# Will this change to a Trainium2 kernel pass its check?

The kernel runs 3 model parts in a row (pythia1b, helium, granmoe) on the 8 cores of one Trainium2 chip. It is written with Tile and Bass and kept as a source tree under src/, which a build step joins into one file. The check builds it, runs it in the instruction-level simulator with the race detector on, and compares the outputs with a reference. The source before the change passes.

## The change

~~~diff
--- a/src/common/exchange.py
+++ b/src/common/exchange.py
@@ -53,9 +53,9 @@
     return Mark(k.ports[name].arrived, k.ports[name].total, None)
 def sent(k, name):
     return Mark(k.ports[name].sent, k.ports[name].own, None)
-def signal(k, name, *after):
+def signal(k, name, buffers, *after):
     port = _open(k, name, after)
-    inst = k.pool.remote_sem_update_broadcast(port.arrived, port.sent)
+    inst = k.pool.remote_sem_update_broadcast(port.arrived, port.sent, release=[k.a[buffer] for buffer in buffers.split()])
     port.total = inst.ins.remote_sem_inc()
 def scatter(k, name, send, recv, *after):
     _send(k, name, recv, send, after, rearrange="R p S t -> S p R t")
--- a/src/granmoe/body.py
+++ b/src/granmoe/body.py
@@ -7,7 +7,7 @@
 from src.helium import finish as h_finish
 def decode(k):
     k.act.preload_act_table_set("natural_log_exp_and_others")
-    lane_1 = h_body.down_lane(k, 1, ("dve", "act", "act", "act", "dve", "act", "dve", "act"))
+    lane_1 = h_body.down_lane(k, 1, ("act",))
     lane_0 = h_finish.fold_on_dve(k, 0)
     squared = project.inputs(k, 6)
     take(lane_1, 2)
--- a/src/granmoe/prepare.py
+++ b/src/granmoe/prepare.py
@@ -46,6 +46,7 @@
         k.hold(on, *k.stream.marks("v_stage"))
         by_lane = k.a["v_past"][:, lane].rearrange("p (b e) -> p b e", b=SEQS)
         k.values_made += (k.done(engine, copy(by_lane[:, seqs], source[:, lane, seqs])),)
+        yield
 def _turned(k, w, outs):
     by_cos, by_sin = (k.a["f_tmp"][:, n, :].rearrange("p (d h e) -> p d h e", d=TILES, h=2) for n in range(2))
     k.hold(k.dve, k.now("dve"))
@@ -72,8 +73,8 @@
     k.hold(k.dve, k.loaded["g_wv"])
     yield from _gained(k, k.a["g_wv"], (k.a["f_v"], k.a["f_v"]))
 def cross_output(k):
-    k.hold(k.dve, k.loaded["g_wo"])
     for q in range(4):
         here, there = slice(32 * q, 32 * q + 32), slice(32 * (q ^ 2), 32 * (q ^ 2) + 32)
         k.output_crossed = k.done("dve", k.dve.tensor_copy(k.a["g_wo"][here, 1, :], k.a["g_wo"][there, 0, :]))
+        yield
 
--- a/src/granmoe/project.py
+++ b/src/granmoe/project.py
@@ -9,9 +9,10 @@
     k.pool.memset(k.a["g_x"], 0.0)
     k.cleared = k.settle("pool", k.pool.memset(k.a["g_mix"], 0.0))
 def keep_residual(k):
+    k.hold(k.pool, arrival(k, "y"))
     for j in range(2):
-        k.hold(k.pool, arrival(k, f"y{j}"))
-        k.kept[j] = k.done("pool", k.pool.tensor_copy(k.a["y_last"][:, j], k.a[f"recv_y{j}"][:, 0:4, HALF - SEQS :]))
+        last = k.a["recv_y"][:, 0:4, (j + 1) * HALF - SEQS : (j + 1) * HALF]
+        k.kept = k.done("pool", k.pool.tensor_copy(k.a["y_last"][:, j], last))
 def inputs(k, bank):
     k.bank(bank)
     out = k.a.f32(bank, P, TILES * SEQS)
--- a/src/helium/body.py
+++ b/src/helium/body.py
@@ -1,5 +1,7 @@
 from src.common import exchange
 from src.common.exchange import arrival, sent
+from src.common.kit import take
+from src.granmoe import prepare
 from src.helium import down, gate_up, norm
 from src.helium.config import HID_TILES
 ROOT_BANK = 1
@@ -12,11 +14,13 @@
         if f == 1:
             norm.root(k, ROOT_BANK)
             k.act.preload_act_table_set("silu_and_others")
-            exchange.signal(k, "read", k.root_summed)
+            exchange.signal(k, "read", "recv_x", k.root_summed)
+    crossed = prepare.cross_output(k)
     for f in range(HID_TILES):
         filled = gate_up.product(k, f, 1)
         gate_up.scale(k, f, filled)
         gate_up.join(k, f)
+        take(crossed, int(1 < f < 6))
     k.gate_up_done = k.now("pe")
 def decoded_parts(k):
     k.hold(k.act, sent(k, "part_a"))
--- a/src/helium/gate_up.py
+++ b/src/helium/gate_up.py
@@ -1,6 +1,7 @@
 from src.common.kit import ACT, ALU
 from src.common.shapes import HALF
 from src.helium.config import tile_rows
+from src.helium.norm import of_tile
 BANKS = (0, 2, 3, 4, 5, 6, 7)
 def _weights(k, name, i, lane, f):
     if name == "w_gate":
@@ -19,7 +20,7 @@
             w, loaded = _weights(k, ("w_gate", "h_up")[which], i, lane, f)
             k.hold(k.pe, loaded)
             first, last = lane == i == 0, lane == 1 and i == 7
-            inst = k.pe.matmul(out, w, k.a[f"recv_y{lane}"][:, i, :], start=first and which == 0, stop=last, skip_group_check=True)
+            inst = k.pe.matmul(out, w, of_tile(k, i, lane), start=first and which == 0, stop=last, skip_group_check=True)
     return k.done("pe", inst)
 def scale(k, f, filled):
     rows = tile_rows(f)
--- a/src/helium/norm.py
+++ b/src/helium/norm.py
@@ -5,21 +5,25 @@
 from src.common.shapes import CORES, HALF, P
 from src.helium.config import WIDTH
 from src.pythia1b.plan import GAIN_H
-def scale_input(k, lane):
-    k.hold(k.dve, k.squared[lane], k.kept[lane])
+def squares(k, n):
+    k.hold(k.act, arrival(k, "y"))
+    half = k.a["recv_y"][:, 4 * n : 4 * n + 4].rearrange("p i f -> p (i f)")
+    k.squared = k.done("act", k.act.activation(k.a[f"h_sq{n}"].rearrange("p r t -> p (r t)"), half, ACT.Square))
+def scale_input(k):
+    k.hold(k.dve, k.squared, k.kept)
     for i in range(CORES):
-        y, gain = k.a[f"recv_y{lane}"][:, i, :], k.a["gains"][:, GAIN_H + 2 * i + lane : GAIN_H + 2 * i + lane + 1]
-        k.scaled[lane] = k.done("dve", k.dve.tensor_scalar(y, y, gain, None, ALU.mult))
-def squares(k, lane):
-    k.hold(k.act, arrival(k, f"y{lane}"))
-    k.squared[lane] = k.done("act", k.act.activation(k.a[f"h_sq{lane}"], k.a[f"recv_y{lane}"], ACT.Square))
+        for j in range(2):
+            gain = k.a["gains"][:, GAIN_H + 2 * i + j : GAIN_H + 2 * i + j + 1]
+            k.scaled = k.done("dve", k.dve.tensor_scalar(of_tile(k, i, j), of_tile(k, i, j), gain, None, ALU.mult))
+def of_tile(k, i, lane):
+    return k.a["recv_y"][:, i, lane * HALF : (lane + 1) * HALF]
 def add_squares(k):
-    lane_0, lane_1 = k.a["h_sq0"], k.a["h_sq1"]
-    exact = lane_1.rearrange("p r t -> p (r t)").bitcast(F32).rearrange("p (r t) -> p r t", r=4)
-    k.hold(k.dve, *k.squared)
-    k.settle("dve", k.dve.tensor_tensor(lane_0, lane_0, lane_1, ALU.add))
-    k.settle("dve", k.dve.tensor_tensor(exact, lane_0[:, 0:4], lane_0[:, 4:8], ALU.add))
-    k.square_sums = k.done("dve", k.dve.tensor_tensor(lane_0[:, 0:2], exact[:, 0:2], exact[:, 2:4], ALU.add))
+    half_0, half_1 = k.a["h_sq0"], k.a["h_sq1"]
+    exact = half_1.rearrange("p r t -> p (r t)").bitcast(F32).rearrange("p (r t) -> p r t", r=4)
+    k.hold(k.dve, k.squared)
+    k.settle("dve", k.dve.tensor_tensor(half_0, half_0, half_1, ALU.add))
+    k.settle("dve", k.dve.tensor_tensor(exact, half_0[:, 0:4], half_0[:, 4:8], ALU.add))
+    k.square_sums = k.done("dve", k.dve.tensor_tensor(half_0[:, 0:2], exact[:, 0:2], exact[:, 2:4], ALU.add))
 def root(k, bank):
     k.bank(bank)
     k.hold(k.pe, k.square_sums)
--- a/src/pythia1b/finish.py
+++ b/src/pythia1b/finish.py
@@ -17,16 +17,12 @@
                     out = k.a[to][there, :, at + P * m : at + P * m + QUAD]
                     k.residual_turned = k.done("dve", k.dve.transpose(out, rows[:, m]))
         yield
-def _add(k, half, lane, parts):
-    bias, x = k.a["bias"][:, B_OUT + lane : B_OUT + lane + 1], k.a[f"x_{half}"][:, lane, :]
+def fold(k, half):
+    k.hold(k.dve, arrival(k, f"part_{half}"))
+    take(sum_parts(k, k.a["recv_p"]))
     k.hold(k.dve, k.residual_turned, k.now("dve"))
-    return k.done("dve", k.dve.scalar_tensor_tensor(k.a[f"own_{half}"][:, lane, :], x, bias, parts, ALU.add, ALU.add))
-def fold_b(k, lane):
-    k.hold(k.dve, arrival(k, f"part_b{lane}"))
-    take(sum_parts(k, k.a[f"recv_p{lane}"]))
-    return _add(k, "b", lane, k.a["fold_tmp"][:, 0, :HALF])
-def fold_a(k):
-    k.hold(k.dve, arrival(k, "part_a"))
-    take(sum_parts(k, k.a["recv_pa"]))
-    return [_add(k, "a", j, k.a["fold_tmp"][:, 0, j * HALF : (j + 1) * HALF]) for j in range(2)][-1]
+    for j in range(2):
+        bias, x, parts = k.a["bias"][:, B_OUT + j : B_OUT + j + 1], k.a[f"x_{half}"][:, j, :], k.a["fold_tmp"][:, 0, j * HALF : (j + 1) * HALF]
+        own = k.dve.scalar_tensor_tensor(k.a[f"own_{half}"][:, j, :], x, bias, parts, ALU.add, ALU.add)
+    return k.done("dve", own)
 
--- a/src/pythia1b/plan.py
+++ b/src/pythia1b/plan.py
@@ -26,11 +26,8 @@
     ("x_b", "act", 16896, (P, 2, HALF), BF16, "down_b", "up"),
     ("x_a", "act", 17664, (P, 2, HALF), BF16, "down_b", "decode"),
     ("send_p", "act", 21504, (P, TILES, HALF), BF16, "down_b", "gate_up"),
-    ("recv_p0", "act", 27648, (P, 8, HALF), BF16, "front", "down_a"),
-    ("recv_p1", "act", 30720, (P, 8, HALF), BF16, "front", "down_a"),
-    ("recv_pa", "act", 27648, (P, 8, 2 * HALF), BF16, "gate_up", "decode"),
-    ("recv_y0", "act", 6144, (P, 8, HALF), BF16, "down_b", "gate_up"),
-    ("recv_y1", "act", 9216, (P, 8, HALF), BF16, "down_b", "gate_up"),
+    ("recv_p", "act", 27648, (P, 8, 2 * HALF), BF16, "front", "decode"),
+    ("recv_y", "act", 6144, (P, 8, 2 * HALF), BF16, "down_b", "gate_up"),
     ("own_b", "const", 4096, (P, 2, HALF), BF16, "down_b", "decode"),
     ("own_a", "const", 4864, (P, 2, HALF), BF16, "hdown", "decode"),
     ("fold_tmp", "act", 12288, (P, 2, 2 * HALF), F32, "down_b", "decode"),
--- a/src/pythia1b/second.py
+++ b/src/pythia1b/second.py
@@ -1,5 +1,5 @@
 from src.common import exchange
-from src.common.exchange import arrival, both_lanes, lane_of, row_transfer, sent
+from src.common.exchange import arrival, both_lanes, row_transfer, sent
 from src.common.fold import to_rows
 from src.common.kit import take
 from src.common.shapes import HALF
@@ -17,18 +17,14 @@
     take(prepare.fold_weights(k))
     k.weights_folded = k.now("dve")
 def down(k, half, tiles):
+    if half == "a":
+        k.hold(k.act, sent(k, "part_b"))
     for n, d in enumerate(tiles):
-        if not half:
-            k.hold(k.act, sent(k, f"part_b{d % 2}"))
-        mlp.down_tiles(k, [d], half, slice(0, HALF), 4 + n % 4, k.a["send_p"][:, d : d + 1, :])
+        mlp.down_tiles(k, [d], "ab".index(half), slice(0, HALF), 4 + n % 4, k.a["send_p"][:, d : d + 1, :])
         yield
     k.parts_kept, k.down_done = k.now("act"), k.now("pe")
-def down_half_b(k):
-    for lane in range(2):
-        take(down(k, 1, range(lane, 16, 2)))
-        exchange.scatter(k, f"part_b{lane}", lane_of(k.a["send_p"], lane), k.a[f"recv_p{lane}"], k.parts_kept)
-def send_half_a(k):
-    exchange.scatter(k, "part_a", both_lanes(k.a["send_p"]), k.a["recv_pa"], k.parts_kept, arrival(k, "y1"))
+def send_parts(k, half, *after):
+    exchange.scatter(k, f"part_{half}", both_lanes(k.a["send_p"]), k.a["recv_p"], k.parts_kept, *after)
 def turn_keys(k):
     transposed = [prepare.transpose_keys(k, group, bank) for group, bank in enumerate(KEY_BANKS)]
     k.hold(k.dve, k.weights_folded)
@@ -36,10 +32,9 @@
     for group, bank in enumerate(KEY_BANKS):
         prepare.keep_keys(k, group, bank, transposed[group], ("dve", "act")[group % 2])
     k.keys_made = (k.now("dve"), k.now("act"))
-def gather_half_b(k, lane):
-    folded = finish.fold_b(k, lane)
-    exchange.gather(k, f"y{lane}", k.a["own_b"][:, lane, :], k.a[f"recv_y{lane}"], folded, arrival(k, f"part_b{lane}"), k.keys_read)
-    return folded
+def gather_half_b(k):
+    k.folded_b = finish.fold(k, "b")
+    exchange.gather(k, "y", k.a["own_b"].rearrange("p j t -> p (j t)"), k.a["recv_y"], k.folded_b, arrival(k, "part_b"), k.keys_read)
 def turn_rows(k, half, *ready):
     halves = [(slice(96 * n, 96 * n + 96), k.a["piece"][:, n, :]) for n in range(2)]
     return to_rows(k, k.a[f"own_{half}"], halves, ROWS_BANK, ("act", "act"), *ready)
--- a/src/schedule.py
+++ b/src/schedule.py
@@ -41,23 +41,21 @@
         exchange.all_sent(k)
     store.decoded(k)
 def finish_first(k, section):
-    section.finish("recv_y0", k.scaled[0])
+    section.finish("recv_y", k.scaled)
     section.finish_loads("w_gate")
-    finish_banks(k, section, 0)
-    section.finish("recv_y1", k.scaled[1])
-    finish_banks(k, section, *range(1, 8))
+    finish_banks(k, section, *range(8))
     section.finish("h_sq0", k.square_sums)
     section.finish_loads("h_up_lo h_up_hi h_down v_stage g_wo")
     section.finish("x w_v w_q w_k h_a h_m w_up", k.up_done)
     section.finish("w_o w_down hid_a hid_b mix_t", k.down_done)
     section.finish("send_p", k.parts_kept)
-    section.finish("recv_p0 recv_p1 fold_tmp own_b", k.folded_b)
+    section.finish("recv_p fold_tmp own_b", k.folded_b)
     section.finish("x_own x_a x_b", k.residual_turned)
     section.finish("piece rows_b", k.pieces_b[-1])
     section.finish("k_past", k.keys_read)
     section.finish("keys_t", k.keys_repeated)
     section.finish("f_q f_k f_v", k.weights_folded)
-    section.finish("y_last", k.kept[1])
+    section.finish("y_last", k.kept)
     section.finish("g_x g_mix", k.cleared)
     section.finish("rows_2", k.small["biases"].now())
     section.finish_others(k.up_done)
@@ -65,7 +63,8 @@
     section.finish("h_hid h_root h_tmp0 h_tmp1", k.joined[-1])
     section.finish("h_down recv_x", k.now("pe"))
     finish_banks(k, section, 2, 3, 4, 0)
-    section.finish("w_gate h_up_lo h_up_hi recv_y0 recv_y1", k.gate_up_done)
+    section.finish("w_gate h_up_lo h_up_hi recv_y", k.gate_up_done)
+    section.finish("g_wo", k.output_crossed)
     section.finish("h_sq0", k.root_summed)
     section.finish("send_x", k.shared)
     section.finish("send_h", k.now("dve"), k.now("act"))
@@ -83,7 +82,6 @@
         store.rows_landed(k, section, rows)
     out(k)
 def layer_one(k):
-    k.squared, k.kept, k.scaled = ([None] * 2 for _ in range(3))
     for sp_half, act_half in zip(load.prompt(k, 0), load.prompt(k, 1)):
         k.stream.load(k.sp, *sp_half)
         k.stream.load(k.act, *act_half)
@@ -93,46 +91,50 @@
     vectors.load_own(k)
     k.stream.feed(g_load.projections(k) + g_load.keys(k))
     prompt.projections(k, prompt.front(k))
-    k.stream.feed(h_load.gate(k) + h_load.up_low(k), k.k_filled)
+    k.stream.feed(h_load.gate(k), k.k_filled)
     prompt.attention_and_up(k)
     k.hold(k.pool, k.softmax_done)
     project.clear(k)
     second.up_first_half(k, range(2))
     second.prepare_on_dve(k)
-    second.down_half_b(k)
+    take(second.down(k, "b", range(16)))
+    second.send_parts(k, "b")
     second.turn_keys(k)
     second.up_first_half(k, range(2, 8))
-    k.folded_b = [second.gather_half_b(k, lane) for lane in range(2)][-1]
-    k.stream.feed(h_load.up_high(k) + h_load.down(k) + g_load.output(k), k.up_done, arrival(k, "y1"), sent(k, "y1"))
+    second.gather_half_b(k)
+    k.stream.feed(h_load.up_low(k), arrival(k, "y"), sent(k, "y"))
+    k.stream.feed(h_load.up_high(k) + h_load.down(k) + g_load.output(k), k.up_done)
     prepare.repeat_keys(k)
     project.keep_residual(k)
-    half_a = second.down(k, 0, range(16))
-    take(half_a, 8)
+    half_a = second.down(k, "a", range(16))
+    for n in range(2):
+        take(half_a, 2)
+        h_norm.squares(k, n)
+    take(half_a, 2)
     k.pieces_b = second.turn_rows(k, "b", k.folded_b)
-    second.send_rows(k, "b", *k.pieces_b, arrival(k, "y1"))
+    second.send_rows(k, "b", *k.pieces_b, arrival(k, "y"))
     prepare.load_library(k)
-    for lane in range(2):
-        take(half_a, 2)
-        h_norm.squares(k, lane)
     take(half_a)
-    second.send_half_a(k)
+    second.send_parts(k, "a", arrival(k, "y"))
     k.stream.feed(g_load.values(k), k.down_done)
-    h_norm.scale_input(k, 0)
-    h_norm.scale_input(k, 1)
+    h_norm.scale_input(k)
     h_norm.add_squares(k)
 def layer_two(k):
     h_body.gate_and_up(k)
-    exchange.signal(k, "gated", k.gate_up_done)
+    exchange.signal(k, "gated", "recv_h0 recv_h1 rows_h0 rows_h1", k.gate_up_done)
     prepare.clear_parts(k)
     h_body.decoded_parts(k)
     exchange.gather(k, "x", k.a["send_x"], k.a["recv_x"], k.shared, arrival(k, "read"))
 def end_of_layer_two(k):
-    prepare.sort_values(k)
-    folded_a = finish.fold_a(k)
-    take(h_body.down_lane(k, 0, ("act",)))
+    lane_0, sorted_values = h_body.down_lane(k, 0, ("act",)), prepare.sort_values(k)
+    take(sorted_values, 3)
+    folded_a = finish.fold(k, "a")
+    for _ in range(2):
+        take(lane_0, 2)
+        take(sorted_values, 1)
+    take(lane_0)
     h_body.send_lane(k, 0)
     second.rows_a(k, folded_a)
-    prepare.cross_output(k)
 def layer_three(k):
     g_body.decode(k)
     exchange.to_root(k, [g_finish.parts(k)])
~~~

## Review

The change rewrites the exchange signal, merges recv_y0 and recv_y1, and reorders the schedule. How does src/common/exchange.py open ports, count arrivals and order the signal after its marks?

~~~text
$ cat -n src/common/exchange.py | sed -n '1,80p'
1	from typing import NamedTuple
2	from concourse.libnrt import PhysicalAddress
3	from concourse.replica_groups import get_dma_mask_from_physical, logical_to_physical_core_id
4	from src.common.order import Mark
5	from src.common.shapes import CORES, OWN
6	NODE_CORES, ALL_ENGINES = 128, 16
7	class Port:
8	    def __init__(self, k, name):
9	        self.arrived, self.sent = (k.tc.alloc_semaphore(f"{kind}_{name}") for kind in ("arrived", "sent"))
10	        self.total, self.own = 0, k.pool.remote_dma_broadcast_local_sem_inc
11	def _open(k, name, after):
12	    port = k.ports[name] = Port(k, name)
13	    k.hold(k.pool, *after)
14	    return port
15	def _send(k, name, out, in_, after, **pattern):
16	    port = _open(k, name, after)
17	    inst = k.pool.remote_dma_broadcast_einops(out, in_, port.arrived, port.sent, **pattern)
18	    port.total = inst.ins.remote_sem_inc()
19	class Job(NamedTuple):
20	    name: str
21	    transfers: list
22	    after: tuple
23	    from_root: bool = True
24	def to_root(k, jobs):
25	    ports = [Port(k, job.name) for job in jobs]
26	    for port, job in zip(ports, jobs):
27	        senders = range(0 if job.from_root else 1, CORES)
28	        port.total, port.own = sum(_engines(r) for r in senders) * len(job.transfers), ALL_ENGINES * len(job.transfers)
29	        k.ports[job.name] = port
30	    for arm in k.pool.switch_core_id(n=NODE_CORES):
31	        rank = arm.logical % CORES
32	        root = PhysicalAddress.from_phys(logical_to_physical_core_id(arm.logical - rank))
33	        mask = get_dma_mask_from_physical(arm.pa.phys, root.phys)
34	        assert mask.bit_count() == _engines(rank)
35	        for port, job in zip(ports, jobs):
36	            for mark in job.after:
37	                k.pool.wait_ge(mark.sem, mark.value)
38	            sent = 0
39	            if rank or job.from_root:
40	                for to, source in job.transfers:
41	                    k.pool.remote_dma(to(rank), source, port.arrived, port.sent, root.pnc, root.rid, mask)
42	                    sent += _engines(rank)
43	            if rank:
44	                k.pool.sem_inc(port.arrived, port.total)
45	            if sent < port.own:
46	                k.pool.sem_inc(port.sent, port.own - sent)
47	def all_sent(k):
48	    for name in k.ports:
49	        k.hold(k.pool, sent(k, name))
50	def _engines(rank):
51	    return ALL_ENGINES if rank < CORES // 2 else 8
52	def arrival(k, name):
53	    return Mark(k.ports[name].arrived, k.ports[name].total, None)
54	def sent(k, name):
55	    return Mark(k.ports[name].sent, k.ports[name].own, None)
56	def signal(k, name, *after):
57	    port = _open(k, name, after)
58	    inst = k.pool.remote_sem_update_broadcast(port.arrived, port.sent)
59	    port.total = inst.ins.remote_sem_inc()
60	def scatter(k, name, send, recv, *after):
61	    _send(k, name, recv, send, after, rearrange="R p S t -> S p R t")
62	def lane_of(ap, lane):
63	    return ap.rearrange("p (i j) t -> p j i t", j=2)[:, lane]
64	def both_lanes(ap):
65	    return ap.rearrange("p (i j) t -> p i (j t)", j=2)
66	def gather(k, name, mine, every, *after):
67	    _send(k, name, every, mine, after, repeat="R p f -> S p R f")
68	def row_transfer(piece, rows):
69	    return lambda rank: rows[:, rank * OWN : (rank + 1) * OWN], piece
~~~

The printed lines show a fresh Port for each named message, with the marks after it held on pool, and signal sending a semaphore update with no release list. What order do the sections in src/schedule.py give the reuses of memory?

~~~text
$ cat -n src/schedule.py | sed -n '1,80p'
1	from src.common import consts, exchange, store, vectors
2	from src.common.exchange import arrival, row_transfer, sent
3	from src.common.kit import take
4	from src.common.shapes import OWN
5	from src.granmoe import body as g_body
6	from src.granmoe import finish as g_finish
7	from src.granmoe import load as g_load
8	from src.granmoe import prepare
9	from src.granmoe import project
10	from src.helium import body as h_body
11	from src.helium import load as h_load
12	from src.helium import norm as h_norm
13	from src.pythia1b import finish, load, norm, prompt, second
14	def run(k):
15	    with k.open("constants", ends=("pool",)):
16	        consts.emit(k)
17	        norm.constants(k)
18	        prepare.constants(k)
19	    with k.open("first") as section:
20	        layer_one(k)
21	        finish_first(k, section)
22	    stored(k, "rows_b", store.prompt_b)
23	    with k.open("middle") as section:
24	        forget_first(k)
25	        layer_two(k)
26	        finish_middle(k, section)
27	    with k.open("second") as section:
28	        forget_middle(k)
29	        end_of_layer_two(k)
30	        layer_three(k)
31	        section.finish("rows_a", k.pieces_a[-1])
32	        section.finish("rows_h0", k.pieces_h[0])
33	        section.finish("rows_h1", k.pieces_h[1])
34	        section.finish("recv_z", k.part_z)
35	        section.finish("g_rows", k.residual_kept)
36	    stored(k, "rows_a", store.prompt_a)
37	    stored(k, "rows_h0", store.helium_0)
38	    stored(k, "rows_h1", store.helium_1)
39	    with k.open("final"):
40	        g_finish.rows(k, 0)
41	        exchange.all_sent(k)
42	    store.decoded(k)
43	def finish_first(k, section):
44	    section.finish("recv_y0", k.scaled[0])
45	    section.finish_loads("w_gate")
46	    finish_banks(k, section, 0)
47	    section.finish("recv_y1", k.scaled[1])
48	    finish_banks(k, section, *range(1, 8))
49	    section.finish("h_sq0", k.square_sums)
50	    section.finish_loads("h_up_lo h_up_hi h_down v_stage g_wo")
51	    section.finish("x w_v w_q w_k h_a h_m w_up", k.up_done)
52	    section.finish("w_o w_down hid_a hid_b mix_t", k.down_done)
53	    section.finish("send_p", k.parts_kept)
54	    section.finish("recv_p0 recv_p1 fold_tmp own_b", k.folded_b)
55	    section.finish("x_own x_a x_b", k.residual_turned)
56	    section.finish("piece rows_b", k.pieces_b[-1])
57	    section.finish("k_past", k.keys_read)
58	    section.finish("keys_t", k.keys_repeated)
59	    section.finish("f_q f_k f_v", k.weights_folded)
60	    section.finish("y_last", k.kept[1])
61	    section.finish("g_x g_mix", k.cleared)
62	    section.finish("rows_2", k.small["biases"].now())
63	    section.finish_others(k.up_done)
64	def finish_middle(k, section):
65	    section.finish("h_hid h_root h_tmp0 h_tmp1", k.joined[-1])
66	    section.finish("h_down recv_x", k.now("pe"))
67	    finish_banks(k, section, 2, 3, 4, 0)
68	    section.finish("w_gate h_up_lo h_up_hi recv_y0 recv_y1", k.gate_up_done)
69	    section.finish("h_sq0", k.root_summed)
70	    section.finish("send_x", k.shared)
71	    section.finish("send_h", k.now("dve"), k.now("act"))
72	    section.finish("recv_z", k.parts_cleared)
73	    section.finish_others(k.gate_up_done)
74	def finish_banks(k, section, *numbers):
75	    for n in numbers:
76	        section.finish(f"bank{n}", *k.banks[n].free)
77	def forget_first(k):
78	    k.residual_turned = k.square_sums = k.cleared = k.keys_repeated = None
79	def forget_middle(k):
80	    k.joined, k.parts_cleared = [None] * len(k.joined), None
~~~

Which byte offsets and lifetimes does src/pythia1b/plan.py give the tiles beside the merged recv_p and recv_y?

~~~text
$ cat -n src/pythia1b/plan.py | sed -n '1,75p'
1	from src.common.arena import BF16, F32
2	from src.common.shapes import HALF, OWN, P, T, TILES
3	BUFFERS = [
4	    ("x", "w1", 0, (P, 3, 2048), BF16, "front", "front"),
5	    ("w_v", "w1", 12288, (P, 2, 2048), BF16, "front", "qk"),
6	    ("w_q", "w1", 20480, (P, 2, 2048), BF16, "front", "qk"),
7	    ("w_k", "w1", 28672, (P, 2, 2048), BF16, "front", "qk"),
8	    ("h_a", "w1", 36864, (P, TILES, T), BF16, "front", "qk"),
9	    ("h_m", "w1", 49280, (P, TILES, T), BF16, "front", "up"),
10	    ("w_up", "w2", 0, (P, 2, 8192), BF16, "front", "up"),
11	    ("w_o", "w3", 0, (P, 2, 2048), BF16, "front", "down_a"),
12	    ("w_down", "w3", 8192, (P, 8, 2048), BF16, "front", "down_a"),
13	    ("hid_b", "act", 0, (P, 8, HALF), BF16, "attend", "down_b"),
14	    ("hid_a", "act", 3072, (P, 8, HALF), BF16, "down_b", "down_a"),
15	    ("q_t", "act", 6144, (P, 2, T), BF16, "qk", "attend"),
16	    ("k_t", "act", 7680, (P, 2, T), BF16, "qk", "attend"),
17	    ("trig_raw", "act", 9216, (32, 2, T // 32, 32), BF16, "front", "qk"),
18	    ("junk", "act", 12288, (P, 2048), BF16, "front", "front"),
19	    ("v_r", "act", 13824, (P, 3, OWN), BF16, "qk", "attend"),
20	    ("probs", "act", 11520, (P, 3, T), BF16, "attend", "attend"),
21	    ("probs_t", "act", 9216, (P, 3, T), BF16, "attend", "attend"),
22	    ("mix_t", "act", 15360, (P, 2, T), BF16, "attend", "down_a"),
23	    ("rope_tab", "act", 16896, (64, 2, T), BF16, "front", "attend"),
24	    ("rope_tmp", "act", 18432, (64, 2, T), F32, "attend", "attend"),
25	    ("x_own", "act", 66176, (P, 3, OWN), BF16, "front", "down_b"),
26	    ("x_b", "act", 16896, (P, 2, HALF), BF16, "down_b", "up"),
27	    ("x_a", "act", 17664, (P, 2, HALF), BF16, "down_b", "decode"),
28	    ("send_p", "act", 21504, (P, TILES, HALF), BF16, "down_b", "gate_up"),
29	    ("recv_p0", "act", 27648, (P, 8, HALF), BF16, "front", "down_a"),
30	    ("recv_p1", "act", 30720, (P, 8, HALF), BF16, "front", "down_a"),
31	    ("recv_pa", "act", 27648, (P, 8, 2 * HALF), BF16, "gate_up", "decode"),
32	    ("recv_y0", "act", 6144, (P, 8, HALF), BF16, "down_b", "gate_up"),
33	    ("recv_y1", "act", 9216, (P, 8, HALF), BF16, "down_b", "gate_up"),
34	    ("own_b", "const", 4096, (P, 2, HALF), BF16, "down_b", "decode"),
35	    ("own_a", "const", 4864, (P, 2, HALF), BF16, "hdown", "decode"),
36	    ("fold_tmp", "act", 12288, (P, 2, 2 * HALF), F32, "down_b", "decode"),
37	    ("piece", "act", 67712, (96, 2, OWN), BF16, "down_a", "decode"),
38	    ("rows_b", "act", 36864, (96, 2, 2048), BF16, "down_a", "gate_up"),
39	    ("rows_a", "w3", 0, (96, 2, 2048), BF16, "gate_up", "final"),
40	    ("gains", "const", 0, (P, 88), F32, "front", "final"),
41	    ("rows_8", "const", 4096, (9, 1024), BF16, "front", "front"),
42	    ("rows_1", "const", 352, (4, P), BF16, "front", "front"),
43	    ("rows_2", "act", 68736, (15, OWN), BF16, "front", "decode"),
44	    ("bias", "const", 928, (P, 20), F32, "front", "final"),
45	    ("stats", "const", 1024, (P, 3, 24), F32, "front", "front"),
46	    ("moments", "const", 1312, (P, 3, 2), F32, "front", "front"),
47	    ("norm_scale", "const", 1344, (P, 3), F32, "front", "front"),
48	    ("act_sums", "const", 1376, (P, 4), F32, "front", "front"),
49	    ("row_max", "const", 1408, (P, 3, 2), F32, "front", "down_a"),
50	    ("row_sum", "const", 1440, (P, 3, 2), F32, "front", "down_a"),
51	]
52	GAIN_A, BIAS_A, GAIN_M, BIAS_M, GAIN_H, GAIN_G = 0, 16, 32, 48, 64, 80
53	B_Q, B_K, B_V, B_O, B_DOWN, B_UP, B_OUT = 0, 2, 4, 6, 8, 10, 18
~~~

The plan puts recv_p at 27648 and recv_y at 6144, the bytes of the tiles they replace, while recv_p now lives from front to decode. Marks come from src/common/order.py, which exchange.py imports. How do finish marks guard reuse of the tiles' bytes?

~~~text
$ cat -n src/common/order.py | sed -n '1,80p'
1	from typing import NamedTuple
2	ENGINES = ("pe", "act", "dve", "pool", "sp")
3	class Mark(NamedTuple):
4	    sem: object
5	    value: int
6	    section: str | None
7	class Count:
8	    def __init__(self, k, name, step=1):
9	        self.k, self.sem, self.step, self.value = k, k.tc.alloc_semaphore(name), step, 0
10	    def mark(self, inst):
11	        inst.then_inc(self.sem, self.step)
12	        self.value += self.step
13	        return self.now()
14	    def now(self):
15	        return Mark(self.sem, self.value, self.k.section.name)
16	class Bank:
17	    def __init__(self, number):
18	        self.number, self.free = number, ()
19	class Past(dict):
20	    def __missing__(self, name):
21	        return None
22	class Section:
23	    def __init__(self, k, name, ends):
24	        self.k, self.name, self.ends, self.finished = k, name, ends, {}
25	    def finish(self, names, *marks):
26	        for name in names.split():
27	            self.finished[name] = marks
28	    def finish_others(self, mark):
29	        rest = [name for name in self.k.a.touched if name not in self.finished and not name.startswith("bank")]
30	        self.finish(" ".join(rest), mark)
31	    def finish_loads(self, names):
32	        for name in names.split():
33	            self.finished[name] = self.k.stream.marks(name)
34	    def __enter__(self):
35	        k = self.k
36	        assert k.section is None
37	        k.section, k.seen = self, {}
38	        for count in k.all_counts():
39	            count.value = 0
40	        for bank in k.banks:
41	            bank.free = ()
42	        k.a.touched.clear()
43	        k.loaded = Past()
44	        self.done = {}
45	        k.tc.no_sync_barrier()
46	        self.critical = k.tc.tile_critical(name=self.name, done=self.done)
47	        self.critical.__enter__()
48	        return self
49	    def __exit__(self, kind, value, trace):
50	        k = self.k
51	        if kind is None:
52	            self.list_done()
53	        k.section = None
54	        stop = self.critical.__exit__(kind, value, trace)
55	        if kind is None:
56	            k.tc.no_sync_barrier()
57	        return stop
58	    def list_done(self):
59	        k = self.k
60	        ends = [k.counts[name].now() for name in self.ends if k.counts[name].value]
61	        lists = {(m.sem, m.value): [] for marks in self.finished.values() for m in marks}
62	        free = {f"bank{b.number}": b.free for b in k.banks}
63	        for name in sorted(k.a.touched):
64	            marks = self.finished.get(name) or free.get(name) or ends
65	            for mark in marks:
66	                assert mark.section == self.name, f"{name}: finished at a mark of section {mark.section}"
67	                lists.setdefault((mark.sem, mark.value), []).append(k.a.whole(name))
68	        for c in k.all_counts():
69	            if c.value:
70	                lists.setdefault((c.sem, c.value), [])
71	        self.done.update(lists)
72	def hold(k, engine, marks):
73	    for mark in marks:
74	        if mark is None:
75	            continue
76	        assert mark.section in (None, k.section.name), f"a mark of section {mark.section} is waited for in {k.section.name}"
77	        key = (id(engine), id(mark.sem))
78	        if k.seen.get(key, 0) < mark.value:
79	            engine.wait_ge(mark.sem, mark.value)
80	            k.seen[key] = mark.value
~~~

The section code lists done marks for touched tiles at the end. What waits and tiles stand in src/granmoe/prepare.py for the values and g_wo?

~~~text
$ cat -n src/granmoe/prepare.py | sed -n '1,78p'
1	from concourse import bass_isa
2	from src.common.consts import diagonal
3	from src.common.kit import ALU
4	from src.common.shapes import P
5	from src.granmoe.config import COLUMNS, HEAD, LANES, NEW, PAST, ROWS, SEQS, TILES
6	from src.pythia1b.plan import GAIN_G
7	GROUP = 3
8	def constants(k):
9	    parity, pick = k.a["parity"], k.a["pick_new"]
10	    k.settle("pool", k.pool.memset(parity, 0.0))
11	    k.settle("pool", k.pool.memset(parity[0:64, :, 0, :], 1.0))
12	    k.settle("pool", k.pool.memset(parity[64:128, :, 1, :], 1.0))
13	    k.settle("pool", k.pool.memset(pick, 0.0))
14	    k.settle("pool", diagonal(k, pick, NEW, 1.0, step=0))
15	def transpose_keys(k, group, bank):
16	    k.bank(bank)
17	    k.hold(k.pe, k.loaded["k_past"])
18	    out = k.a.bf16(bank, P, GROUP, LANES, ROWS)
19	    for g in range(GROUP):
20	        for lane in range(LANES):
21	            for parity in range(2):
22	                b = 2 * (group * GROUP + g) + parity
23	                keys = k.a["k_past"][:, b, HEAD * lane : HEAD * (lane + 1)]
24	                half = out[HEAD * parity : HEAD * (parity + 1), g, lane, :]
25	                last = k.pe.transpose(half, keys, k.a["ident"][:ROWS, :ROWS])
26	    k.keys_read = k.done("pe", last)
27	    return k.keys_read
28	def keep_keys(k, group, bank, transposed, engine):
29	    on, copy = (k.dve, k.dve.tensor_copy) if engine == "dve" else (k.act, k.act.copy)
30	    k.hold(on, transposed)
31	    pairs = k.a["keys_t"][:, group * GROUP : (group + 1) * GROUP, :PAST]
32	    k.release(bank, k.done(engine, copy(pairs, k.a.bf16(bank, P, GROUP, PAST))))
33	def repeat_keys(k):
34	    k.hold(k.pool, *k.keys_made)
35	    k.keys_repeated = k.done("pool", k.pool.tensor_copy(k.a["keys_t"][:, :, PAST:], k.a["keys_t"][:, :, : COLUMNS - PAST]))
36	def load_library(k):
37	    k.settle("pool", k.pool.partition_all_reduce(k.a["row_sum"][:, 0, :], k.a["row_max"][:, 0, :], P, bass_isa.ReduceOp.max))
38	def clear_parts(k):
39	    k.hold(k.pool, k.gate_up_done)
40	    k.parts_cleared = k.settle("pool", k.pool.memset(k.a["recv_z"], 0.0))
41	def sort_values(k):
42	    source, k.values_made = k.a["v_stage"].rearrange("p b (l e) -> p l b e", l=LANES), ()
43	    every, first, rest = slice(0, SEQS), slice(0, SEQS // 2), slice(SEQS // 2, SEQS)
44	    for lane, seqs, engine in ((0, every, "dve"), (1, every, "dve"), (2, first, "dve"), (2, rest, "act"), (3, every, "act")):
45	        on, copy = (k.dve, k.dve.tensor_copy) if engine == "dve" else (k.act, k.act.copy)
46	        k.hold(on, *k.stream.marks("v_stage"))
47	        by_lane = k.a["v_past"][:, lane].rearrange("p (b e) -> p b e", b=SEQS)
48	        k.values_made += (k.done(engine, copy(by_lane[:, seqs], source[:, lane, seqs])),)
49	def _turned(k, w, outs):
50	    by_cos, by_sin = (k.a["f_tmp"][:, n, :].rearrange("p (d h e) -> p d h e", d=TILES, h=2) for n in range(2))
51	    k.hold(k.dve, k.now("dve"))
52	    for n, product in enumerate((by_cos, by_sin)):
53	        trig = k.a["g_trig"][:, n, :].unsqueeze(1).unsqueeze(1).broadcast_to([P, TILES, 2, 32])
54	        yield k.done("dve", k.dve.tensor_tensor(product, w.rearrange("p d (h e) -> p d h e", h=2), trig, ALU.mult))
55	    c, s = by_cos, by_sin
56	    k.hold(k.dve, k.now("dve"))
57	    yield k.done("dve", k.dve.tensor_tensor(c[:, :, 0, :], c[:, :, 0, :], s[:, :, 1, :], ALU.subtract))
58	    yield k.done("dve", k.dve.tensor_tensor(c[:, :, 1, :], c[:, :, 1, :], s[:, :, 0, :], ALU.add))
59	    k.hold(k.dve, k.now("dve"))
60	    yield from _gained(k, k.a["f_tmp"][:, 0, :].rearrange("p (d m) -> p d m", d=TILES), outs)
61	def _gained(k, w, outs):
62	    gain = k.a["gains"][:, GAIN_G : GAIN_G + TILES].unsqueeze(2).broadcast_to([P, TILES, HEAD])
63	    for copy, out in enumerate(outs):
64	        yield k.done("dve", k.dve.tensor_tensor(out[:, :, copy * HEAD : (copy + 1) * HEAD], w, gain, ALU.mult))
65	def fold_weights(k):
66	    k.hold(k.dve, k.biases_made, k.loaded["g_wq"])
67	    f_q = [k.a["f_q"][:, :, g, :] for g in range(2)]
68	    for g in range(2):
69	        yield from _turned(k, k.a["g_wq"][:, :, g * HEAD : (g + 1) * HEAD], (f_q[g], f_q[1 - g]))
70	    k.hold(k.dve, k.loaded["g_wk"])
71	    yield from _turned(k, k.a["g_wk"], (k.a["f_k"], k.a["f_k"]))
72	    k.hold(k.dve, k.loaded["g_wv"])
73	    yield from _gained(k, k.a["g_wv"], (k.a["f_v"], k.a["f_v"]))
74	def cross_output(k):
75	    k.hold(k.dve, k.loaded["g_wo"])
76	    for q in range(4):
77	        here, there = slice(32 * q, 32 * q + 32), slice(32 * (q ^ 2), 32 * (q ^ 2) + 32)
78	        k.output_crossed = k.done("dve", k.dve.tensor_copy(k.a["g_wo"][here, 1, :], k.a["g_wo"][there, 0, :]))
~~~

The lines of prepare.py showed output_crossed set in cross_output, which moves from section second to section middle. In what order do the second-stage functions in src/pythia1b/second.py issue the holds on send_p, recv_p and own_b?

~~~text
$ cat -n src/pythia1b/second.py | sed -n '1,52p'
1	from src.common import exchange
2	from src.common.exchange import arrival, both_lanes, lane_of, row_transfer, sent
3	from src.common.fold import to_rows
4	from src.common.kit import take
5	from src.common.shapes import HALF
6	from src.granmoe import prepare
7	from src.pythia1b import finish, mlp
8	ROWS_BANK = 1
9	UP_BANKS = (6, 7, 5, 1, 6, 7, 0, 2)
10	KEY_BANKS = (0, 2, 3, 4)
11	def up_first_half(k, tiles):
12	    for f in tiles:
13	        mlp.gelu(k, f, 0, UP_BANKS[f], mlp.up(k, f, 0, UP_BANKS[f]))
14	    k.up_done = k.now("pe")
15	def prepare_on_dve(k):
16	    take(finish.turn_residual(k))
17	    take(prepare.fold_weights(k))
18	    k.weights_folded = k.now("dve")
19	def down(k, half, tiles):
20	    for n, d in enumerate(tiles):
21	        if not half:
22	            k.hold(k.act, sent(k, f"part_b{d % 2}"))
23	        mlp.down_tiles(k, [d], half, slice(0, HALF), 4 + n % 4, k.a["send_p"][:, d : d + 1, :])
24	        yield
25	    k.parts_kept, k.down_done = k.now("act"), k.now("pe")
26	def down_half_b(k):
27	    for lane in range(2):
28	        take(down(k, 1, range(lane, 16, 2)))
29	        exchange.scatter(k, f"part_b{lane}", lane_of(k.a["send_p"], lane), k.a[f"recv_p{lane}"], k.parts_kept)
30	def send_half_a(k):
31	    exchange.scatter(k, "part_a", both_lanes(k.a["send_p"]), k.a["recv_pa"], k.parts_kept, arrival(k, "y1"))
32	def turn_keys(k):
33	    transposed = [prepare.transpose_keys(k, group, bank) for group, bank in enumerate(KEY_BANKS)]
34	    k.hold(k.dve, k.weights_folded)
35	    k.hold(k.act, k.weights_folded)
36	    for group, bank in enumerate(KEY_BANKS):
37	        prepare.keep_keys(k, group, bank, transposed[group], ("dve", "act")[group % 2])
38	    k.keys_made = (k.now("dve"), k.now("act"))
39	def gather_half_b(k, lane):
40	    folded = finish.fold_b(k, lane)
41	    exchange.gather(k, f"y{lane}", k.a["own_b"][:, lane, :], k.a[f"recv_y{lane}"], folded, arrival(k, f"part_b{lane}"), k.keys_read)
42	    return folded
43	def turn_rows(k, half, *ready):
44	    halves = [(slice(96 * n, 96 * n + 96), k.a["piece"][:, n, :]) for n in range(2)]
45	    return to_rows(k, k.a[f"own_{half}"], halves, ROWS_BANK, ("act", "act"), *ready)
46	def rows_a(k, folded):
47	    k.hold(k.act, sent(k, "rows_b"))
48	    k.pieces_a = turn_rows(k, "a", folded)
49	    send_rows(k, "a", *k.pieces_a, arrival(k, "part_a"))
50	def send_rows(k, half, *after):
51	    halves = [row_transfer(k.a["piece"][:, n, :], k.a[f"rows_{half}"][:, n]) for n in range(2)]
52	    exchange.to_root(k, [exchange.Job(f"rows_{half}", halves, after)])
~~~

In what order does src/helium/body.py issue the signal and the sends of the halves?

~~~text
$ cat -n src/helium/body.py | sed -n '1,36p'
1	from src.common import exchange
2	from src.common.exchange import arrival, sent
3	from src.helium import down, gate_up, norm
4	from src.helium.config import HID_TILES
5	ROOT_BANK = 1
6	DOWN_BANKS = (2, 3, 4, 0)
7	def gate_and_up(k):
8	    k.joined, k.gated = [None] * HID_TILES, [None] * HID_TILES
9	    k.act.preload_act_table_set("natural_log_exp_and_others")
10	    for f in range(HID_TILES):
11	        gate_up.product(k, f, 0)
12	        if f == 1:
13	            norm.root(k, ROOT_BANK)
14	            k.act.preload_act_table_set("silu_and_others")
15	            exchange.signal(k, "read", k.root_summed)
16	    for f in range(HID_TILES):
17	        filled = gate_up.product(k, f, 1)
18	        gate_up.scale(k, f, filled)
19	        gate_up.join(k, f)
20	    k.gate_up_done = k.now("pe")
21	def decoded_parts(k):
22	    k.hold(k.act, sent(k, "part_a"))
23	    k.hold(k.dve, sent(k, "part_a"))
24	    down.last_tokens(k, ROOT_BANK, range(6))
25	    down.product(k, 0, DOWN_BANKS[-1], range(6))
26	    filled = down.last_tokens(k, ROOT_BANK, range(6, 7))
27	    down.keep_last(k, ROOT_BANK, filled)
28	    down.keep_part(k, 0, DOWN_BANKS[-1], down.product(k, 0, DOWN_BANKS[-1], range(6, 7)), "act")
29	def down_lane(k, lane, engines):
30	    for n, d in enumerate(range(2 - lane, 16, 2)):
31	        bank = DOWN_BANKS[(n + 7 * lane) % 4]
32	        down.keep_part(k, d, bank, down.product(k, d, bank, range(HID_TILES)), engines[n % len(engines)])
33	        yield
34	def send_lane(k, lane):
35	    send = exchange.lane_of(k.a["send_h"], lane)
36	    exchange.scatter(k, f"part_h{lane}", send, k.a[f"recv_h{lane}"], k.now("act"), k.now("dve"), arrival(k, "gated"))
~~~

Which waits do the matmuls and scalings of src/helium/gate_up.py make, since of_tile replaces the two lanes of recv_y there?

~~~text
$ cat -n src/helium/gate_up.py | sed -n '1,35p'
1	from src.common.kit import ACT, ALU
2	from src.common.shapes import HALF
3	from src.helium.config import tile_rows
4	BANKS = (0, 2, 3, 4, 5, 6, 7)
5	def _weights(k, name, i, lane, f):
6	    if name == "w_gate":
7	        block, load = k.a["w_gate"][:, i, :], k.loaded[f"w_gate{i}"]
8	    elif i < 6:
9	        block, load = k.a["h_up_lo"][:, i, :], k.loaded[f"h_up_lo{i}"]
10	    else:
11	        block, load = k.a["h_up_hi"][:, i - 6, :], k.loaded[f"h_up_hi{i - 6}"]
12	    return block.rearrange("p (j c) -> p j c", j=2)[:, lane, 128 * f : 128 * f + tile_rows(f)], load
13	def product(k, f, which):
14	    if which == 0:
15	        k.bank(BANKS[f])
16	    out = k.a.f32(BANKS[f], tile_rows(f), 2, HALF)[:, which, :]
17	    for lane in range(2):
18	        for i in range(8):
19	            w, loaded = _weights(k, ("w_gate", "h_up")[which], i, lane, f)
20	            k.hold(k.pe, loaded)
21	            first, last = lane == i == 0, lane == 1 and i == 7
22	            inst = k.pe.matmul(out, w, k.a[f"recv_y{lane}"][:, i, :], start=first and which == 0, stop=last, skip_group_check=True)
23	    return k.done("pe", inst)
24	def scale(k, f, filled):
25	    rows = tile_rows(f)
26	    tmp, root = k.a[f"h_tmp{f % 2}"][:rows], k.a["h_root"][:rows].unsqueeze(1).broadcast_to([rows, 2, HALF])
27	    k.hold(k.dve, filled, k.root_ready, k.joined[f - 2] if f > 1 else None)
28	    scaled = k.done("dve", k.dve.tensor_tensor(tmp, k.a.f32(BANKS[f], rows, 2, HALF), root, ALU.mult))
29	    k.release(BANKS[f], scaled)
30	    k.hold(k.act, scaled)
31	    k.gated[f] = k.done("act", k.act.activation(tmp[:, 0, :], tmp[:, 0, :], ACT.Silu))
32	def join(k, f):
33	    tmp = k.a[f"h_tmp{f % 2}"][: tile_rows(f)]
34	    k.hold(k.dve, k.gated[f])
35	    k.joined[f] = k.done("dve", k.dve.tensor_tensor(k.a["h_hid"][: tile_rows(f), f, :], tmp[:, 0, :], tmp[:, 1, :], ALU.mult))
~~~

What does the library say the release list of remote_sem_update_broadcast means?

~~~text
$ grep -rnE 'release=|release:|remote_sem_update_broadcast' lib/concourse
(library or docs, not printed)
~~~

The library grep pointed to bass_core_rust.pyi line 341 and tile.py line 1262 for the release list, whose meaning is still open. Which engine does down_tiles in src/pythia1b/mlp.py use to write send_p, and after which weights and marks?

~~~text
$ cat -n src/pythia1b/mlp.py | sed -n '1,57p'
1	from src.common.kit import ACT
2	from src.common.shapes import HALF, P, TILES, by_tile
3	from src.pythia1b.config import HID_TILES, LANES
4	from src.pythia1b.plan import B_UP
5	HIDDEN_OF = ("hid_a", "hid_b")
6	def tokens_of(half):
7	    return slice(half * HALF, (half + 1) * HALF)
8	def _up_product(k, d, f, half, out, start):
9	    k.hold(k.pe, k.loaded[f"w_up{d // 4}"], k.h_m_ready[d])
10	    cols = by_tile(k.a["w_up"], LANES)[:, d, :].rearrange("p (q g) -> p g q", g=HID_TILES)[:, f, :]
11	    return k.pe.matmul(out, cols, k.a["h_m"][:, d, tokens_of(half)], start=start, stop=d == TILES - 1, skip_group_check=True)
12	def up(k, f, half, bank):
13	    k.bank(bank)
14	    out = k.a.f32(bank, P, HALF)
15	    for d in range(TILES):
16	        last = _up_product(k, d, f, half, out, d == 0)
17	    return k.done("pe", last)
18	def up_slowly(k, half, banks):
19	    for bank in banks:
20	        k.bank(bank)
21	    for d in range(TILES):
22	        for n, bank in enumerate(banks):
23	            out = k.a.f32(bank, P, 2, HALF)
24	            for m in range(2):
25	                last = _up_product(k, d, 2 * n + m, half, out[:, m, :], d == 0 and m == 0)
26	        if d % 4 == 3:
27	            yield k.done("pe", last)
28	def gelu(k, f, half, bank, filled, place=0):
29	    k.hold(k.act, filled)
30	    out, bias = k.a.f32(bank, P, 2, HALF)[:, place, :], k.a["bias"][:, B_UP + f : B_UP + f + 1]
31	    hid = k.a[HIDDEN_OF[half]][:, f, :]
32	    k.hid_ready[half, f] = k.done("act", k.act.activation(hid, out, ACT.Gelu_apprx_tanh, bias=bias, scale=1.0))
33	    k.release(bank, k.hid_ready[half, f])
34	def down(k, d, half, tokens, out, start=True):
35	    i, j = divmod(d, 2)
36	    there = slice(half * HALF + tokens.start, half * HALF + tokens.stop)
37	    parts = [("w_o", k.mixed, k.a["w_o"][:, e, :], k.a["mix_t"][:, e, there]) for e in range(2)]
38	    for f in range(HID_TILES):
39	        parts.append((f"w_down{f // 2}", k.hid_ready[half, f], k.a["w_down"][:, f, :], k.a[HIDDEN_OF[half]][:, f, tokens]))
40	    for n, (name, ready, w, moving) in enumerate(parts):
41	        k.hold(k.pe, k.loaded[name], ready)
42	        cols = w.rearrange("p (i q j) -> p i j q", i=8, j=2)[:, i, j, :]
43	        last = k.pe.matmul(out, cols, moving, start=start and n == 0, stop=n == len(parts) - 1, skip_group_check=not start)
44	    return last
45	def down_steps(k, tiles, half, tokens, bank, send, step):
46	    k.bank(bank)
47	    out = k.a.f32(bank, P, len(tiles), tokens.stop - tokens.start)
48	    for n, d in enumerate(tiles):
49	        last = down(k, d, half, tokens, out[:, n, :], start=n == 0)
50	        if n == len(tiles) - 1:
51	            k.hold(k.act, k.done("pe", last))
52	            k.release(bank, k.done("act", k.act.copy(send, out)))
53	        if n % step == step - 1:
54	            yield
55	def down_tiles(k, tiles, half, tokens, bank, send):
56	    for _ in down_steps(k, tiles, half, tokens, bank, send, 1):
57	        pass
~~~

down_steps writes send_p with act alone. What does tile.py, at the line that the release grep gave, say about a signal's release list?

~~~text
$ cat -n lib/concourse/tile.py | sed -n '1222,1300p'
(library or docs, not printed)
~~~

The previous lines left open when root_summed is reached, which now guards the release of recv_x. Which instruction of src/helium/norm.py makes root_summed, and after which marks?

~~~text
$ cat -n src/helium/norm.py | sed -n '1,32p'
1	from src.common.arena import F32
2	from src.common.exchange import arrival
3	from src.common.kit import ACT, ALU
4	from src.common.norms import inverse_root
5	from src.common.shapes import CORES, HALF, P
6	from src.helium.config import WIDTH
7	from src.pythia1b.plan import GAIN_H
8	def scale_input(k, lane):
9	    k.hold(k.dve, k.squared[lane], k.kept[lane])
10	    for i in range(CORES):
11	        y, gain = k.a[f"recv_y{lane}"][:, i, :], k.a["gains"][:, GAIN_H + 2 * i + lane : GAIN_H + 2 * i + lane + 1]
12	        k.scaled[lane] = k.done("dve", k.dve.tensor_scalar(y, y, gain, None, ALU.mult))
13	def squares(k, lane):
14	    k.hold(k.act, arrival(k, f"y{lane}"))
15	    k.squared[lane] = k.done("act", k.act.activation(k.a[f"h_sq{lane}"], k.a[f"recv_y{lane}"], ACT.Square))
16	def add_squares(k):
17	    lane_0, lane_1 = k.a["h_sq0"], k.a["h_sq1"]
18	    exact = lane_1.rearrange("p r t -> p (r t)").bitcast(F32).rearrange("p (r t) -> p r t", r=4)
19	    k.hold(k.dve, *k.squared)
20	    k.settle("dve", k.dve.tensor_tensor(lane_0, lane_0, lane_1, ALU.add))
21	    k.settle("dve", k.dve.tensor_tensor(exact, lane_0[:, 0:4], lane_0[:, 4:8], ALU.add))
22	    k.square_sums = k.done("dve", k.dve.tensor_tensor(lane_0[:, 0:2], exact[:, 0:2], exact[:, 2:4], ALU.add))
23	def root(k, bank):
24	    k.bank(bank)
25	    k.hold(k.pe, k.square_sums)
26	    out = k.a.f32(bank, P, HALF)
27	    for r in range(2):
28	        last = k.pe.matmul(out, k.a["ones"], k.a["h_sq0"][:, r, :], start=r == 0, stop=r == 1)
29	    k.root_summed = k.done("pe", last)
30	    k.hold(k.act, k.root_summed)
31	    k.root_ready = inverse_root(k, k.a["h_root"], out, WIDTH, k.a["eps"])
32	    k.release(bank, k.root_ready)
~~~

The last lines showed that root_summed follows the matmuls that read h_sq0. Do the holds found for recv_p, recv_y, send_p, g_wo and both signals carry the changed kernel through the check?

## Verdict

1. The change merges the lane messages of recv_p and recv_y, delays h_up_lo, moves the g_wo crossing, interleaves sorting and names release buffers. The merged tiles keep the old bytes (plan.py 29-33).
2. recv_p reuse: part_a holds arrival y; each core sends y after folded_b and part_b, so the half b sums are read before the overwrite.
3. recv_y: the gather still holds keys_read and part_b. scale_input holds the last square on act and the last copy on pool; the section lists the last scale.
4. send_p: only act copies appear in down_steps (mlp.py 51-52); act holds sent part_b before half a.
5. h_up_lo loads later, in the old order, after the k_filled hold; gate_up.py 20 runs in section middle, where loaded is empty (order.py 43), so it gives no wait; the load marks listed at the end of section first (schedule.py 50) guard it.
6. g_wo: loaded is empty in a later section (order.py 43), so the old hold gave no wait either; the listed load marks guard it. Four steps run at f 2 to 5, and output_crossed is listed in middle.
7. The signals follow root_summed and gate_up_done, after the readers of h_sq0, recv_y and w_gate. release adds names, likely no narrower order; the Rust code was not read, so this is open.
8. Holds point backwards in issue order. The open release weighs most and likely passes.

Forecast: passes.

## The check

~~~text
tile_stack_pythia1b_helium_granmoe.py: 42 modules, 1690 lines
Relative error of output 0 in the simulator: 4.123e-03
Relative error of output 1 in the simulator: 4.884e-03
Relative error of output 2 in the simulator: 4.925e-03
1 passed
~~~

## What the pass rests on

The check passed, with errors of 4.123e-03, 4.884e-03 and 4.925e-03 on the three outputs. Half b now leaves send_p in one part_b message, and half a is copied into the same bytes. Does the hold on sent part_b alone keep these apart?

The hold on sent part_b in src/pythia1b/second.py makes act wait until the transfer of half b has read send_p. Half a then overwrites send_p through the act copies of down_steps. Its first two tiles come before the act wait for arrival y in squares, so that later wait cannot cover them. Without the hold no line that was read orders these copies behind the reads of the transfer, and the race detector should report a data race on send_p.

~~~diff
--- a/src/pythia1b/second.py
+++ b/src/pythia1b/second.py
@@ -17,8 +17,6 @@
     take(prepare.fold_weights(k))
     k.weights_folded = k.now("dve")
 def down(k, half, tiles):
-    if half == "a":
-        k.hold(k.act, sent(k, "part_b"))
     for n, d in enumerate(tiles):
         mlp.down_tiles(k, [d], "ab".index(half), slice(0, HALF), 4 + n % 4, k.a["send_p"][:, d : d + 1, :])
         yield
~~~

The build should succeed, and the race detector should stop the run with a RaceCondition between an act copy into send_p and the part_b remote DMA that reads send_p.

~~~text
tile_stack_pythia1b_helium_granmoe.py: 42 modules, 1688 lines
E   concourse.bass_interp.WorkerRaceCondition: Worker process crashed during simulation: 1 (exit code 1), 2 (exit code 1), 3 (exit code 1), 4 (exit code 1), 5 (exit code 1), 6 (exit code 1), 7 (exit code 1), 8 (exit code 1)
E   Worker 1 raised bass_rust.RaceCondition: Single-core race (core 0)
E   WRITE(timed_kernel/send_p_1030) without proper synchronization with prior op READ(timed_kernel/send_p_1030) that updates sent_part_b to 16, but this WRITE only waited on sent_part_b >= 0. The prior op reads the source of core 0's remote-DMA group 0: 1 of 8 directions arrived; core 0 semaphore 118: arrival value 2, this WRITE is ordered after 0 (semaphore values counted in increments since the start of the program).
E   Prior Instruction I-1247 :  PL RemoteDMABroadcastHostgenTriggerAnt out=[dt.bfloat16@timed_kernel/recv_p_1245_set:[[3072, 128], [1, 3072]]] in=[dt.bfloat16@timed_kernel/send_p_1030_set:[[3072, 128], [1, 3072]]] contiguous_bytes=768 remote_sem=118 remote_sem_name=arrived_part_b local_sem_update=SyncUpdate(sync_type='semaphore', id=119, ant_name='sent_part_b', update_mode='sem-add-imm', update_value=16, update_reg=None) src_stride_d=768 src_stride_i=262144 src_stride_j=0 dst_stride_s=768 dst_stride_i=262144 dst_stride_j=0 dim_i=128 dim_j=1 dst_shared=False cce=0 cce_dtype=0 replica_group_size=8 port_peer_only=False  layer=timed_kernel
E   Current Instruction I-1552 : ACT TensorCopy wait:S[count_pe]>=74 out=[dt.bfloat16@timed_kernel/send_p_1030_set:[[3072, 128], [1, 192]]] in=[dt.float32@bank4_set:[[512, 128], [1, 192]]]  update:S[count_act]++1 layer=timed_kernel
E   Prior READ AP: PhysicalAccessPattern(ap=[[3072, 128], [1, 384]], offset=0, dtype=dt.bfloat16, dynamic_ap_info=None, memref='timed_kernel/send_p_1030', memsetref='timed_kernel/send_p_1030_set', shape_register=None, bass_ap=None)
E   Current WRITE AP: PhysicalAccessPattern(ap=[[3072, 128], [1, 192]], offset=0, dtype=dt.bfloat16, dynamic_ap_info=None, memref='timed_kernel/send_p_1030', memsetref='timed_kernel/send_p_1030_set', shape_register=None, bass_ap=None)
E   Shadow view of prior READ:1080
E   Shadow view of current WRITE:855
E   Prior Instruction Traceback:
E     File "test_sim_stack_pythia1b_helium_granmoe.py", line 1161, in test_tile_stack_pythia1b_helium_granmoe
E       _rtest()
E     File "test_sim_stack_pythia1b_helium_granmoe.py", line 867, in test_tile_stack_pythia1b_helium_granmoe
E       _ret = tile_stack_pythia1b_helium_granmoe_kernel(tc, ins, outs)
E     File "src/main.py:23, in tile_stack_pythia1b_helium_granmoe_kernel
E       schedule__run(k)
E     File "src/schedule.py:20, in schedule__run
E       schedule__layer_one(k)
E     File "src/schedule.py:101, in schedule__layer_one
E       pythia1b_second__send_parts(k, "b")
E     File "src/pythia1b/second.py:25, in pythia1b_second__send_parts
E       common_exchange__scatter(k, f"part_{half}", common_exchange__both_lanes(k.a["send_p"]), k.a["recv_p"], k.parts_kept, *after)
E     File "src/common/exchange.py:61, in common_exchange__scatter
E       common_exchange___send(k, name, recv, send, after, rearrange="R p S t -> S p R t")
E     File "src/common/exchange.py:17, in common_exchange___send
E       inst = k.pool.remote_dma_broadcast_einops(out, in_, port.arrived, port.sent, **pattern)
E     File "concourse/bass.py", line 830, in remote_dma_broadcast_einops
E   Current Instruction Traceback:
E     File "test_sim_stack_pythia1b_helium_granmoe.py", line 1161, in test_tile_stack_pythia1b_helium_granmoe
E       _rtest()
E     File "test_sim_stack_pythia1b_helium_granmoe.py", line 867, in test_tile_stack_pythia1b_helium_granmoe
E       _ret = tile_stack_pythia1b_helium_granmoe_kernel(tc, ins, outs)
E     File "src/main.py:23, in tile_stack_pythia1b_helium_granmoe_kernel
E       schedule__run(k)
E     File "src/schedule.py:20, in schedule__run
E       schedule__layer_one(k)
E     File "src/schedule.py:111, in schedule__layer_one
E       common_kit__take(half_a, 2)
E     File "src/common/kit.py:38, in common_kit__take
...
E     File "src/pythia1b/mlp.py:52, in pythia1b_mlp__down_steps
E       k.release(bank, k.done("act", k.act.copy(send, out)))
E   caused by RuntimeError: in instruction I-1552: OpDebugInfo(OpDebugInfoData { op_name: None, tensorizer_id: None, filename: Some("tile_stack_pythia1b_helium_granmoe.py"), lineno: Some(1248), bass_funcname: Some("pythia1b_mlp__down_steps"), kernel_name: Some("test_tile_stack_pythia1b_helium_granmoe:timed_kernel"), 
E   (The other workers' errors are in this exception's `raised`, and on stderr.)
1 failed
~~~

## Why

In src/pythia1b/second.py the changed kernel sends half b of send_p as one part_b transfer, and act later copies half a into the same tile in down_steps of src/pythia1b/mlp.py. Before the first of these copies, act holds sent part_b. The changed kernel with that hold passed. With only the hold taken away, the run failed with a RaceCondition: an act TensorCopy into send_p had waited only on sent_part_b >= 0, while the transfer's read of send_p updates sent_part_b to 16. The runs isolate this hold alone, not the orders around recv_p, recv_y, h_up_lo and g_wo, nor the effect of the release lists. To carry away: act's copies of half a into send_p held where they waited for the sent semaphore of the half b transfer that read the same bytes.

Read before the verdict: src/common/exchange.py:1-80, src/schedule.py:1-80, src/pythia1b/plan.py:1-75, src/common/order.py:1-80, src/granmoe/prepare.py:1-78, src/pythia1b/second.py:1-52, src/helium/body.py:1-36, src/helium/gate_up.py:1-35, src/pythia1b/mlp.py:1-57, lib/concourse/tile.py:1222-1300, src/helium/norm.py:1-32.
